# Will this change to a Trainium2 kernel pass its check?

The kernel runs 3 model parts in a row (dcn, ernie, nllbd) on the 8 cores of one Trainium2 chip. It is written with Tile and Bass and kept as a source tree under src/, which a build step joins into one file. The check builds it, runs it in the instruction-level simulator with the race detector on, and compares the outputs with a reference. The source before the change passes.

## The change

~~~diff
--- a/src/ernie/config.py
+++ b/src/ernie/config.py
@@ -9,7 +9,6 @@
     "ernie_w_k": (None, "core_a"),
     "ernie_w_v": (None, "core_a"),
     "ernie_w_o": (ALL, None),
-    "ernie_w_down": (ALL, None),
     "ernie_w_gate": (None, ALL),
     "ernie_w_up": (None, ALL),
 }
--- /dev/null
+++ b/src/ernie/down_b.py
@@ -0,0 +1,16 @@
+from src.common.layout import chunk_columns
+PIECES = 4
+def piece(k, w, n, bank):
+    per, last = 24 // PIECES, 23
+    hid, t = k["hid_allB"], w.own
+    with k.section(f"down B{n}", w.chain) as s:
+        for kk in range(per * n, per * n + per):
+            weight, at = (k["wd_a"], kk) if kk < 20 else (k["wd_b"], kk - 20)
+            act = hid[:, kk // 3, kk % 3 * t : kk % 3 * t + t]
+            for c in range(8):
+                mm = k.nc.tensor.matmul(
+                    bank[:, c * t : c * t + t], lhsT=weight[:, at, chunk_columns(c)], rhs=act, start=kk == 0 and c == 0, stop=kk == last and c == 7
+                )
+        ready = s.PE.mark(mm)
+        s.done(ready, hid, bank, *([k["wd_a"], k["wd_b"]] if n == PIECES - 1 else [k["wd_a"]]))
+
--- a/src/ernie/mlp.py
+++ b/src/ernie/mlp.py
@@ -23,6 +23,10 @@
         s.wait(k.dve, turned)
         gated = s.DVE.mark(nc.vector.scalar_tensor_tensor(g[:, :], th[:, :], 1.0, gate, ADD, MUL))
         s.wait(k.dve, gated)
-        done = s.DVE.mark(nc.vector.scalar_tensor_tensor(hid[:, m, :], g[:, :], 0.5, up, MUL, MUL))
+        if w.name == "A":
+            out, hidden, other = hid[:, m, :], g[:, :], up
+        else:
+            out, hidden, other = hid[:, :, m, :], *(ap.rearrange("p (r t) -> p r t", r=8) for ap in (g[:, :], up))
+        done = s.DVE.mark(nc.vector.scalar_tensor_tensor(out, hidden, 0.5, other, MUL, MUL))
         s.done(done, hid, th, g, gate, up)
 
--- a/src/ernie/plan.py
+++ b/src/ernie/plan.py
@@ -10,7 +10,7 @@
             ("w_o", "a_qkv", "n_mlp", [128, 2, 1024], BF),
             ("w_gate", "a_qkv", "end", [128, 8, 384], BF),
             ("w_up", "a_qkv", "end", [128, 8, 384], BF),
-            ("w_down", "a_qkv", "end", [128, 3, 1024], BF),
+            ("w_down", "a_qkv", "a_mlp", [128, 3, 1024], BF),
         ),
         (
             KEEP,
@@ -23,6 +23,11 @@
         (
             0,
             ("root1B", "end", "end", [128, 4, 1024], BF),
+        ),
+        (0, ("wd_a", "n_mlp", "n_mlp", [128, 20, 1024], BF)),
+        (
+            W,
+            ("wd_b", "n_mlp", "n_mlp", [128, 4, 1024], BF),
         ),
     )
 def wave_a():
@@ -74,7 +79,7 @@
     at = lambda kb: B_WORK + int(kb * KB)
     return blocks(
         (at(0), ("sq_yB", "a_o", "a_o", [128, 8, 512], BF)),
-        (at(0), *((f"shareB{i}", "n_self", "n_mlp", [128, 8, 4, 64], BF) for i in range(2))),
+        (at(0), *((f"shareB{i}", "n_self", "n_self", [128, 8, 4, 64], BF) for i in range(2))),
         (
             at(8),
             ("rstdB", "a_o", "a_down", [128, 512], F32),
@@ -82,7 +87,7 @@
             *((f"rawB{i}", "a_o", "a_down", [128, 512], BF) for i in range(3)),
             ("prodB", "a_o", "a_down", [128, 2, 512], BF),
         ),
-        (at(8), *((f"partsB{i}", "n_self", "end", [128, 8, 256], BF) for i in range(2))),
+        (at(8), *((f"partsB{i}", "n_self", "n_cross", [128, 8, 256], BF) for i in range(2))),
         (
             at(21),
             ("qB", "a_qkv", "n_self", [128, 2, 512], BF),
@@ -106,7 +111,8 @@
             ("h2B", "n_cross", "n_cross", [128, 8, 64], BF),
         ),
         (at(27), *((f"{n}B{i}", "n_mlp", "n_mlp", [128, 512], F32) for n in ("th", "g") for i in range(2))),
-        (at(22), ("hidB", "n_cross", "n_mlp", [128, 3, 512], BF)),
+        (at(22), ("hidB", "n_mlp", "n_mlp", [128, 8, 3, 64], BF)),
+        (at(8), ("hid_allB", "n_mlp", "n_mlp", [128, 8, 192], BF)),
         (at(16), ("y1B", "end", "end", [128, 8, 64], BF), ("rows1B", "end", "end", [64, 1024], BF)),
     )
 def plan():
--- a/src/ernie/tokens.py
+++ b/src/ernie/tokens.py
@@ -37,8 +37,8 @@
         s.done(scaled, x1, h2, r)
 def down_residual(k, w, bank):
     nc, x1, y1 = k.nc, k["x1" + w.name], k["y1" + w.name]
-    with k.section(f"y1 {w.name}", w.chain, ["ident"]) as s:
-        wide = sum_parts(k, w, s, bank)
+    with k.section(f"y1 {w.name}", w.chain, ["ident"] if w.name == "A" else []) as s:
+        wide = sum_parts(k, w, s, bank) if w.name == "A" else bank[:, : 8 * w.own].rearrange("p (c t) -> p c t", c=8)
         if w.name == "A":
             odd = s.DVE.mark(nc.vector.tensor_tensor(k["odd"][:, :, :], wide[:, :, 1::2], x1[:, :, 1::2], ADD))
             s.done(odd, k["odd"])
--- a/src/ernie/wave_b.py
+++ b/src/ernie/wave_b.py
@@ -1,7 +1,7 @@
 from src.common import exchange
 from src.common.views import flat, heads, own_tokens
 from src.dcn import output
-from src.ernie import attend_b, mlp, project, share, tokens
+from src.ernie import attend_b, down_b, mlp, project, share, tokens
 from src.ernie.config import A, B
 def projections(k, rank):
     def scales():
@@ -57,8 +57,11 @@
     return {f"r{wave.name}{pair}": one(wave, pair) for wave in (A, B) for pair in range(4)}
 def last(k):
     tokens.down_residual(k, B, k.bank(2))
-    tokens.rows(k, B, k.bank(2))
+    tokens.rows(k, B, k.bank(3))
+def down(k):
+    pieces = {f"d{n}": lambda n=n: down_b.piece(k, B, n, k.bank(2)) for n in range(down_b.PIECES)}
+    return pieces | opening(exchange.swap, k, "hid_allB", lambda: heads(k["hidB"]), "d")
 def pieces(k, rank):
     out = projections(k, rank) | attention(k) | shared(k, "o", "mix W_o B", "w_o", "mixB") | residual(k)
-    return out | rows_of_y0(k) | feed_forward(k) | shared(k, "d", "hid W_down B", "w_down", "hidB") | {"y1": lambda: last(k)}
+    return out | rows_of_y0(k) | feed_forward(k) | down(k) | {"y1": lambda: last(k)}
 
--- a/src/ernie/weights.py
+++ b/src/ernie/weights.py
@@ -1,3 +1,4 @@
+import concourse.bass as bass
 from concourse import mybir
 from src.common.layout import mapped_rows, plain_rows
 MUL = mybir.AluOpType.mult
@@ -8,8 +9,12 @@
     return k[name], [(k[name][:, :, :], plain_rows(k.ins["ernie_" + name]))]
 def attention(k):
     return [mapped(k, name) for name in ("w_q", "w_k", "w_v")]
-def others(k):
-    return [plain(k, "w_o"), mapped(k, "w_gate"), mapped(k, "w_up"), plain(k, "w_down")]
+def others(k, rank):
+    down = k.ins["ernie_w_down"][bass.ds(rank * 384, 384), :]
+    return [plain(k, "w_o"), mapped(k, "w_gate"), mapped(k, "w_up"), (k["w_down"], [(k["w_down"][:, :, :], plain_rows(down))])]
+def all_of_down(k):
+    part = lambda t, at, j: (t[:, at : at + 2, :], plain_rows(k.ins["ernie_w_down"][j * 128 : j * 128 + 256, :]))
+    return [(k["wd_a"], [part(k["wd_a"], j, j) for j in range(0, 20, 2)]), (k["wd_b"], [part(k["wd_b"], j, 20 + j) for j in (0, 2)])]
 def fold_in(k, s, name, gain, landed=()):
     w = k[name]
     for mark in landed:
--- a/src/schedule.py
+++ b/src/schedule.py
@@ -24,7 +24,7 @@
         tables.append(table)
     return Kernel(tc, ins, outs, Arena(tc, [dcn_plan.plan(), ernie_plan.plan(), nllbd_plan.plan(), constants, *tables], STAGES, TOTAL))
 def stream_on(k, stream):
-    stream.issue("ernie", weights.others(k), 2)
+    stream.issue("ernie", weights.others(k, stream.rank), 2)
     stream.issue("nllbd", [nllbd_weights.loads(k, name) for name in ("n_qkv", "n_cq", "n_o", "n_co", "n_up", "n_down")], 1)
 def between(k, stream, sums):
     k.at("a_qkv")
@@ -82,7 +82,7 @@
         send([k["rows1A"][:, :]])
     beside("s5 s6 s7 rA2")
     return root0, root1
-def nllbd(k, beside, root0, root1):
+def nllbd(k, stream, beside, root0, root1):
     mixed, b_v = k["n_mix_all"][:, :, :], k["n_bias"][:, V : V + 1]
     k.at("n_self")
     state.start(k)
@@ -110,6 +110,7 @@
         k.sp.dma_start(k.outs[1][0:256, :].rearrange("(r t) f -> r t f", r=8), root1[:, :, :])
     state.project(k, "xn1", "xn0", "n_co", (0, 1), 12)
     k.at("n_mlp")
+    stream.issue("w_down", weights.all_of_down(k))
     state.centred(k, "xn0", 0)
     beside("g0")
     with exchange.swap(k, k["n_parts"][:, :, :], "a1") as send:
@@ -118,12 +119,12 @@
         beside("u0 g1 a0")
         nllbd_mlp.share(k, "xn0", (0, 1))
         send(k["n_part"][:, :, :])
-    beside("u1 g2 a1 u2 a2")
+    beside("u1 g2 a1 u2 open_d a2 send_d rB3")
     root = k["root2"][:, :, :]
     with exchange.gather(k, root, "a0") as send:
         nllbd_mlp.finish(k, (0, 1))
         send(k["y2rows"][:, :])
-    beside("open_dx d0 rB3 d1 d2 send_dx open_dy d3 d4 send_dy")
+    beside("d0 d1 d2 d3")
     nllbd_mlp.order(k)
     k.sp.dma_start(k.outs[2][:, :], k["y2out"][:, :])
     k.at("end")
@@ -157,7 +158,7 @@
         def beside(names):
             for name in names.split():
                 pieces.pop(name.replace("_", " "))()
-        nllbd(k, beside, *ernie(k, stream, beside))
+        nllbd(k, stream, beside, *ernie(k, stream, beside))
         finish(k, beside)
         assert not pieces, pieces
     k.arena.close()
~~~

## Review

The change replaces the shared W_down B product by a full product over loaded wd_a and wd_b after a swap of hidB. Which files of the source tree place memory, issue loads and run exchanges, by their names?

~~~text
$ wc -l src/*
     1 src/NAME
   206 src/build.py
    60 src/common/arena.py
    31 src/common/columns.py
    38 src/common/consts.py
    60 src/common/exchange.py
    20 src/common/kernel.py
     7 src/common/layout.py
    24 src/common/norm.py
    34 src/common/order.py
    21 src/common/pairs.py
    12 src/common/softmax.py
    27 src/common/stream.py
     9 src/common/views.py
     5 src/common/warm.py
     8 src/dcn/config.py
    71 src/dcn/cross.py
    30 src/dcn/deep.py
    17 src/dcn/flow.py
    95 src/dcn/layers.py
    59 src/dcn/load.py
    59 src/dcn/norm.py
    54 src/dcn/output.py
    28 src/dcn/plan.py
    58 src/ernie/attend_a.py
    65 src/ernie/attend_b.py
    29 src/ernie/config.py
    27 src/ernie/mlp.py
   113 src/ernie/plan.py
   120 src/ernie/project.py
    43 src/ernie/share.py
    22 src/ernie/tables.py
    57 src/ernie/tokens.py
    63 src/ernie/wave_b.py
    23 src/ernie/weights.py
     9 src/main.py
   116 src/nllbd/attend.py
    11 src/nllbd/config.py
    40 src/nllbd/memory.py
    73 src/nllbd/mlp.py
    62 src/nllbd/plan.py
    51 src/nllbd/state.py
    39 src/nllbd/weights.py
   163 src/schedule.py
  2160 total
~~~

The listing named src/ernie/plan.py at 113 lines, which the change edits in five places. Which tiles lie at the offsets KEEP, W and B_WORK, and from which stage until which stage do they live?

~~~text
$ cat -n src/ernie/plan.py | sed -n '1,80p'
1	from src.common.arena import BF, F32, KB, blocks
2	W, B_WORK, A_WORK, KEEP = 64 * KB, 94 * KB, 142 * KB, 175 * KB
3	def weights():
4	    return blocks(
5	        (
6	            W,
7	            ("w_q", "dcn", "a_mlp", [128, 8, 256], BF),
8	            ("w_k", "dcn", "a_mlp", [128, 8, 128], BF),
9	            ("w_v", "dcn", "a_mlp", [128, 8, 128], BF),
10	            ("w_o", "a_qkv", "n_mlp", [128, 2, 1024], BF),
11	            ("w_gate", "a_qkv", "end", [128, 8, 384], BF),
12	            ("w_up", "a_qkv", "end", [128, 8, 384], BF),
13	            ("w_down", "a_qkv", "end", [128, 3, 1024], BF),
14	        ),
15	        (
16	            KEEP,
17	            ("tab", "dcn", "a_o", [128, 2, 768], BF),
18	            ("y_allA", "start", "n_self", [128, 8, 256], BF),
19	            ("y_allB", "a_qkv", "end", [128, 8, 512], BF),
20	        ),
21	        (A_WORK, ("turn_rows", "start", "dcn", [128, 2, 6, 64], BF), ("turn_dup", "start", "dcn", [128, 2, 6, 64, 2], BF)),
22	        (198 * KB, *((f"rows0_{i}", "a_o", "end", [128, 1024], BF) for i in range(2))),
23	        (
24	            0,
25	            ("root1B", "end", "end", [128, 4, 1024], BF),
26	        ),
27	    )
28	def wave_a():
29	    at = lambda kb: A_WORK + int(kb * KB)
30	    return blocks(
31	        (
32	            at(0),
33	            ("kA", "a_qkv", "n_self", [128, 256], BF),
34	            ("vA", "a_qkv", "n_self", [128, 2, 128], BF),
35	            ("qA", "a_qkv", "a_attn", [128, 2, 256], BF),
36	            ("x0A", "a_qkv", "a_o", [128, 8, 32], BF),
37	            ("x1A", "a_o", "a_down", [128, 8, 32], F32),
38	            ("partsA", "a_attn", "a_down", [128, 8, 256], BF),
39	            ("h2_allA", "a_o", "a_mlp", [128, 8, 256], BF),
40	        ),
41	        (
42	            at(12),
43	            ("sq_yA", "a_qkv", "a_qkv", [128, 8, 256], BF),
44	            ("rstdA", "a_qkv", "a_qkv", [128, 256], F32),
45	            ("csA", "a_qkv", "a_qkv", [128, 2, 256], BF),
46	            ("rawA", "a_qkv", "a_qkv", [128, 3, 256], BF),
47	            ("vTA", "a_qkv", "a_qkv", [128, 256], BF),
48	            ("prodA", "a_qkv", "a_qkv", [128, 6, 256], BF),
49	        ),
50	        (
51	            at(12),
52	            ("pA", "a_attn", "a_attn", [128, 768], BF),
53	            ("pTA", "a_attn", "a_attn", [128, 768], BF),
54	            ("statA", "a_attn", "a_attn", [128, 2, 4], F32),
55	            ("mixA", "a_attn", "a_attn", [128, 2, 256], BF),
56	        ),
57	        (
58	            at(17),
59	            ("shareA", "a_attn", "a_mlp", [128, 8, 8, 32], BF),
60	            ("sqA", "a_o", "a_o", [128, 8, 32], BF),
61	            ("rA", "a_o", "a_o", [128, 32], F32),
62	            ("h2A", "a_o", "a_o", [128, 8, 32], BF),
63	            *((f"{n}A{i}", "a_mlp", "a_mlp", [128, 256], F32) for n in ("th", "g") for i in range(2)),
64	            ("hidA", "a_mlp", "a_mlp", [128, 3, 256], BF),
65	        ),
66	        (
67	            at(30),
68	            ("y1A", "a_down", "end", [128, 8, 32], BF),
69	            ("odd", "a_down", "a_down", [128, 8, 16], BF),
70	            ("rows1A", "a_down", "end", [32, 1024], BF),
71	        ),
72	    )
73	def wave_b():
74	    at = lambda kb: B_WORK + int(kb * KB)
75	    return blocks(
76	        (at(0), ("sq_yB", "a_o", "a_o", [128, 8, 512], BF)),
77	        (at(0), *((f"shareB{i}", "n_self", "n_mlp", [128, 8, 4, 64], BF) for i in range(2))),
78	        (
79	            at(8),
80	            ("rstdB", "a_o", "a_down", [128, 512], F32),
~~~

The weights block puts w_q, w_k, w_v at W until a_mlp. The changed wd_a takes 20*1024*2 bytes, 40 KB, at offset 0. Hazards named: wd_a or wd_b over live tiles, hid_allB over partsB or remote writes, swap landing early, bank 2, semaphore counts. hidB itself is now swapped, into hid_allB. How do swap and gather open their exchange and place the slots R?

~~~text
$ cat -n src/common/exchange.py | sed -n '1,60p'
1	from contextlib import contextmanager
2	from concourse import mybir
3	from concourse.replica_groups import CoreAddress, get_dma_mask_from_physical, logical_to_physical_core_id
4	from concourse.tile import Entry
5	GROUP = [list(range(8))]
6	ARMS = 128
7	POOL, SP = mybir.EngineType.Pool, mybir.EngineType.SP
8	def rank_of(arm):
9	    return arm.logical % 8
10	def route(arm, rank):
11	    here = arm.pa.phys
12	    there = logical_to_physical_core_id(arm.logical - rank_of(arm) + rank)
13	    to, mask = CoreAddress.from_physical(there), get_dma_mask_from_physical(here, there)
14	    return dict(pid=to.pnc, routing_id=to.rid, dma_engine_mask=mask), bin(mask).count("1")
15	def entry(hearers):
16	    table = {}
17	    for core in range(ARMS):
18	        here, chip = logical_to_physical_core_id(core), core - core % 8
19	        row = []
20	        for rank in hearers(core % 8):
21	            there = logical_to_physical_core_id(chip + rank)
22	            mask = get_dma_mask_from_physical(here, there)
23	            row.append((there, (mask & -mask).bit_length() - 1))
24	        table[here] = tuple(row)
25	    return Entry(first=tuple(table[here] for here in range(ARMS)))
26	@contextmanager
27	def opened(k, dst, stream, send, entry=None):
28	    outs = dst if isinstance(dst, list) else [dst]
29	    with k.tc.collective(entry=entry, replica_groups=GROUP, shared_outs=outs, sems=1, stream=stream) as cc:
30	        yield lambda src: send(cc, dst, src)
31	def pair(k, dst, stream="pair"):
32	    def send(cc, dst, src):
33	        (arrived,) = cc.sems
34	        for arm in k.tc.SwitchCoreId([POOL], n=ARMS):
35	            to, engines = route(arm, rank_of(arm) ^ 1)
36	            cc.remote_dma(dst, src, remote_sem=arrived, **to)
37	        cc.wait_inc(arrived, engines, acquire=[dst])
38	    return opened(k, dst, stream, send, entry(lambda rank: [rank ^ 1]))
39	def broadcast(cc, dst, src, **pattern):
40	    (arrived,) = cc.sems
41	    cc.wait_inc(arrived, cc.remote_dma_broadcast_einops(dst, src, remote_sem=arrived, **pattern), acquire=[dst])
42	def gather(k, dst, stream):
43	    return opened(k, dst, stream, lambda cc, dst, src: broadcast(cc, dst, src, repeat="R p f -> S p R f"))
44	def swap(k, dst, stream):
45	    return opened(k, dst, stream, lambda cc, dst, src: broadcast(cc, dst, src, rearrange="R p S f -> S p R f"))
46	def to_root(k, dsts, stream, slot=lambda dst, r: dst[r]):
47	    def send(cc, dsts, sources):
48	        (arrived,) = cc.sems
49	        for arm in k.tc.SwitchCoreId([POOL], n=ARMS):
50	            to, _ = route(arm, 0)
51	            for dst, src in zip(dsts, sources):
52	                cc.remote_dma(slot(dst, rank_of(arm)), src, remote_sem=arrived, **to)
53	            if rank_of(arm) == 0:
54	                total = len(dsts) * sum(bin(get_dma_mask_from_physical(logical_to_physical_core_id(arm.logical + r), arm.pa.phys)).count("1") for r in range(8))
55	                cc.wait_inc(arrived, total, acquire=dsts)
56	    return opened(k, dsts, stream, send, entry(lambda rank: range(1, 8) if rank == 0 else []))
57	def on_root(k):
58	    for arm in k.tc.SwitchCoreId([SP], n=ARMS):
59	        if rank_of(arm) == 0:
60	            yield arm
~~~

Memory is placed by offset with stages, and the new pieces list their tiles in done of a section. How does a section order later users of the same bytes?

~~~text
$ cat -n src/common/order.py | sed -n '1,34p'
1	ENGINES = ("pe", "act", "dve", "pool", "sp")
2	class Line:
3	    def __init__(self, tc, name):
4	        self.name, self.sem, self.count = name, tc.alloc_semaphore(name), 0
5	    def mark(self, inst, by=1):
6	        inst.then_inc(self.sem, by)
7	        self.count += by
8	        return self, self.count
9	class Section:
10	    def __init__(self, k, name, lines, reads):
11	        self.k, self.name, self.lines, self.reads = k, name, lines, reads
12	        self.listed, self.waited = {}, {}
13	        for engine in ENGINES:
14	            setattr(self, engine.upper(), lines[engine])
15	    def __enter__(self):
16	        assert not any(line.count for line in self.k.every_line), "sections do not nest"
17	        self.critical = self.k.tc.tile_critical(name=self.name, done=self.listed)
18	        self.critical.__enter__()
19	        return self
20	    def wait(self, engine, mark):
21	        line, value = mark
22	        if self.waited.get((id(engine), line.name), 0) < value:
23	            self.waited[id(engine), line.name] = value
24	            engine.wait_ge(line.sem, value)
25	    def done(self, mark, *tensors):
26	        line, value = mark
27	        whole = [getattr(t, "tensor", t).ap() for t in tensors]
28	        self.listed.setdefault((line.sem, value), []).extend(whole)
29	    def __exit__(self, *failure):
30	        for line in self.k.every_line:
31	            if line.count:
32	                self.listed.setdefault((line.sem, line.count), []).extend((self.k[t] if isinstance(t, str) else t).ap() for t in self.reads)
33	                line.count = 0
34	        return self.critical.__exit__(*failure)
~~~

The new tile wd_a covers 0 to 40 KB in n_mlp and wd_b covers 64 to 72 KB, so the other plans matter. Which nllbd tiles lie in those bytes, and from which stage until which stage?

~~~text
$ cat -n src/nllbd/plan.py | sed -n '1,62p'
1	from src.common.arena import BF, F32, KB, blocks
2	STATE = [128, 8, 96]
3	def plan():
4	    return blocks(
5	        (
6	            0,
7	            ("n_cq", "a_qkv", "n_cross", [128, 1, 8, 128], BF),
8	            ("n_qkv", "a_qkv", "n_self", [128, 3, 8, 128], BF),
9	            ("n_o", "a_qkv", "n_self", [128, 8, 1024], BF),
10	            ("n_co", "a_qkv", "n_cross", [128, 8, 1024], BF),
11	            ("n_up", "a_qkv", "n_mlp", [128, 8, 512], BF),
12	            ("n_down", "a_qkv", "n_mlp", [128, 4, 1024], BF),
13	        ),
14	        (
15	            190 * KB,
16	            ("mem_rows", "dcn", "a_qkv", [128, 3, 1024], BF),
17	        ),
18	        (165 * KB, ("n_kv", "dcn", "a_attn", [128, 2, 8, 128], BF)),
19	        (169 * KB, ("memT", "a_qkv", "a_attn", [128, 8, 384], BF)),
20	        (
21	            196 * KB,
22	            ("n_ck", "a_qkv", "n_cross", [128, 384], BF),
23	            ("n_cv", "a_qkv", "n_cross", [128, 3, 128], BF),
24	            ("n_bias", "a_down", "n_mlp", [128, 8], F32),
25	            ("n_q", "a_qkv", "n_cross", [128, 2, 96], BF),
26	        ),
27	        (
28	            155 * KB,
29	            ("xn0", "n_self", "n_mlp", STATE, F32),
30	            ("xn1", "n_self", "n_mlp", STATE, F32),
31	            ("n_cent", "n_self", "n_mlp", STATE, BF),
32	            ("n_t", "n_self", "n_mlp", [128, 4, 96], F32),
33	            ("n_vT", "n_self", "n_self", [128, 96], BF),
34	            ("n_xb", "n_self", "n_mlp", STATE, BF),
35	            ("n_sq", "n_self", "n_mlp", STATE, BF),
36	        ),
37	        (
38	            60 * KB,
39	            ("x3_all", "a_down", "n_mlp", [128, 8, 128], BF),
40	            ("n_mix_all", "a_down", "n_cross", [128, 8, 96], BF),
41	        ),
42	        (
43	            167 * KB + 512,
44	            ("n_p", "n_self", "n_cross", [96, 2, 384], BF),
45	            ("n_pT", "n_self", "n_cross", [128, 6, 96], BF),
46	            ("n_k", "n_self", "n_self", [128, 96], BF),
47	            ("n_v", "n_self", "n_self", [96, 128], BF),
48	            ("n_stat", "n_self", "n_cross", [96, 4], F32),
49	            ("n_mix", "n_self", "n_cross", [128, 96], BF),
50	            ("n_r", "n_self", "n_mlp", [128, 96], F32),
51	        ),
52	        (
53	            144 * KB,
54	            ("n_parts", "n_mlp", "n_mlp", STATE, BF),
55	            ("n_hid", "n_mlp", "n_mlp", [128, 4, 96], BF),
56	            ("n_part", "n_mlp", "n_mlp", STATE, BF),
57	            ("y2T", "n_mlp", "n_mlp", [128, 96], BF),
58	            ("y2rows", "n_mlp", "n_mlp", [96, 128], BF),
59	            ("root2", "n_mlp", "end", [96, 8, 128], BF),
60	            ("y2out", "n_mlp", "end", [96, 1024], BF),
61	        ),
62	    )
~~~

The plans show n_cq to n_co filling 0 to 40 KB only until n_cross and n_up starting at 40 KB. Pieces d0 to d3 set start only for kk 0, c 0 and stop only for kk 23, c 7, while the eight column ranges share bank 2. Which documentation lines on the start flag of a matmul say whether the first write of columns c 1 to 7 overwrites or adds to old contents?

~~~text
$ grep -rnE 'start=|start flag|has_written|accumulation group|zero region|pending.?zero' docs
(library or docs, not printed)
~~~

The PSUM page says that on TRN2 a matmul with start clears the bits of its 2 KiB bank in the 32-partition quadrants it writes; the products here write all 128 partitions, so the single start at kk 0, c 0 makes later first writes overwrite, and only bank 2 is written by d0 to d3. A section lists done marks, opens through tile_critical and ends by resetting each line's count to 0. Where do the docs explain tile_critical with done and its semaphores?

~~~text
$ grep -rnE 'tile_critical|done=' docs
(library or docs, not printed)
~~~

The docs grep pointed to docs/trainium-docs/programming-models/02-tile.md lines 118 to 160. What does done= guarantee for entry waits and for a semaphore shared by two sections while readers remain?

~~~text
$ cat -n docs/trainium-docs/programming-models/02-tile.md | sed -n '116,172p'
(library or docs, not printed)
~~~

For a section with done=, the Tile page says that a listed semaphore is counted until the context closes, and that accesses to tensors which alloc_sbuf_tensor_at placed on shared bytes under different names are ordered at the section's edges; reuse of bytes 0 to 40 KB is ordered if the arena places its tiles that way. The open index questions are heads in src/common/views.py and plain_rows in src/common/layout.py. What do the lines of views.py do with a four-axis tile?

~~~text
$ grep -rnE . src/common/views.py
1:import concourse.bass as bass
2:def flat(t):
3:    return t[:, :, :].rearrange("p a b -> p (a b)")
4:def heads(t):
5:    return t[:, :, :, :].rearrange("p a b c -> p a (b c)")
6:def own_tokens(k, rank, w):
7:    y = k["y_all" + w.name][:, :, :].rearrange("p (q h) (c t) -> p q h c t", h=2, c=4)
8:    out = k["x0" + w.name][:, :, :].rearrange("p (h c) t -> p h c t", h=2).unsqueeze(1)
9:    k.sp.dma_start(out, y[:, bass.ds(rank // 2, 1), :, :, bass.ds(rank % 2 * w.own, w.own)])
~~~

The layout file has seven lines and holds plain_rows and chunk_columns. Does plain_rows split rows as chunk times 128 plus partition, which fixes the index kk of wd_a against hid_allB?

~~~text
$ cat -n src/common/layout.py | sed -n '1,7p'
1	def chunk_columns(c, first=0):
2	    at = first + 512 * (c // 4)
3	    return slice(at + c % 4, at + 512, 4)
4	def mapped_rows(w):
5	    return [(slice(4 * h, 4 * h + 4), w[512 * h : 512 * h + 512, :].rearrange("(p c) m -> p c m", c=4)) for h in range(w.shape[0] // 512)]
6	def plain_rows(w):
7	    return w.rearrange("(k p) m -> p k m", p=128)
~~~

heads and plain_rows fit the index kk = 3R + m. A working counterpart could settle the order: n_o seems loaded whole while heads are gathered by R. How does src/nllbd/weights.py load n_o and n_co?

~~~text
$ grep -rnE 'n_o|n_co|plain_rows|mapped_rows|ins\[|w_o\b|w_co\b' src/nllbd
src/nllbd/plan.py:9:            ("n_o", "a_qkv", "n_self", [128, 8, 1024], BF),
src/nllbd/plan.py:10:            ("n_co", "a_qkv", "n_cross", [128, 8, 1024], BF),
src/nllbd/memory.py:8:    return rows, [(rows[:, :, :], k.ins["nllbd_mem"].rearrange("(i p) f -> p i f", p=128))]
src/nllbd/weights.py:2:from src.common.layout import mapped_rows, plain_rows
src/nllbd/weights.py:8:        return t, [(t[:, i, chunks, :], source) for i, n in enumerate(names) for chunks, source in mapped_rows(k.ins["nllbd_w_" + n])]
src/nllbd/weights.py:9:    w = k.ins["nllbd_w_" + first.removeprefix("n_")]
src/nllbd/weights.py:11:        return t, [(t[:, chunks, :], source) for chunks, source in mapped_rows(w)]
src/nllbd/weights.py:13:    return t, [(t[:, j : j + 2, :], plain_rows(w[j * 128 : j * 128 + 256, :])) for j in range(0, chunks, 2)]
~~~

The consumer side of that counterpart is state.project in src/nllbd/state.py, called with n_co in src/schedule.py. Does its chunk index kk pair slot R of n_mix_all with row block R?

~~~text
$ cat -n src/nllbd/state.py | sed -n '28,51p'
28	    return exp
29	def add_bias(k, x, bias):
30	    nc, t, b = k.nc, k[x], k.column[bias]
31	    with k.section(f"add {bias}", reads=["v1_cols"]) as s:
32	        s.done(s.DVE.mark(nc.vector.tensor_tensor(t[:, :, :], t[:, :, :], b[:, :].unsqueeze(2).broadcast_to([128, 8, N]), ADD)), t)
33	def project(k, x, new, w, banks, wait):
34	    nc, mix, old, out, xb = k.nc, k["n_mix_all"], k[x], k[new], k["n_xb"]
35	    with k.section(f"project {w}", reads=["ident"]) as s:
36	        warm(k, k.bank(banks[0]), wait)
37	        for half in range(2):
38	            bank = k.bank(banks[half])
39	            for j in range(4):
40	                c = 4 * half + j
41	                for kk in range(8):
42	                    mm = nc.tensor.matmul(bank[:, j * N : j * N + N], lhsT=k[w][:, kk, chunk_columns(c)], rhs=mix[:, kk, :], start=kk == 0, stop=kk == 7)
43	            ready = s.PE.mark(mm)
44	            cs = slice(4 * half, 4 * half + 4)
45	            s.wait(k.dve, ready)
46	            added = s.DVE.mark(nc.vector.tensor_tensor(out[:, cs, :], bank[:, : 4 * N].rearrange("p (c t) -> p c t", c=4), old[:, cs, :], ADD))
47	            s.wait(k.act, added)
48	            copied = s.ACT.mark(nc.scalar.copy(xb[:, cs, :], out[:, cs, :]))
49	            s.done(added, bank, out, old)
50	        s.done(ready, k[w], mix)
51	        s.done(copied, xb, out)
~~~

The state.project lines pair slot R of n_mix_all with chunk R of its weight, as for n_co, and weights.py line 13 loads such weights by plain_rows. No deciding mismatch was found in the lines read. What does the check give on the changed kernel?

## Verdict

1. The change loads all of w_down into wd_a and wd_b in n_mlp, swaps hidB into hid_allB, and accumulates 24 chunks in bank 2 instead of swapping partial sums.
2. Memory: wd_a takes 20*1024*2 bytes, 0 to 40 KB. n_cq and n_co end there in n_cross, n_qkv and n_o in n_self, and n_up begins at 40 KB. wd_b takes W, whose w_q, w_k, w_v end in a_mlp. hid_allB follows partsB0, now ended in n_cross. By the Tile page (lines 151 to 154), the edges of a section with done= order accesses to tensors that alloc_sbuf_tensor_at placed on shared bytes under different names; order.py lists the tiles in done.
3. Semaphores: listed semaphores are counted on, so the late reader of n_down keeps its value.
4. Bank 2: one start clears the whole bank's bits; later first writes overwrite. y1's DVE read gets its wait from Tile.
5. Index: heads gives (m t), the swap gives R, so kk = 3R + m. The n_co product pairs slot R with row block R in the passing kernel, which supports this order.
6. Still open: the handshake behind opened for hid_allB, not read in the library, and the dynamic row slice rearranged on its own axis. Both likely hold. The row order weighed most and comes out right.

Forecast: passes.

## The check

~~~text
tile_stack_dcn_ernie_nllbd.py: 43 modules, 2031 lines
Relative error of output 0 in the simulator: 2.633e-03
Relative error of output 1 in the simulator: 4.353e-03
Relative error of output 2 in the simulator: 5.528e-03
1 passed
~~~

## What the pass rests on

The check passed with relative errors 2.633e-03, 4.353e-03 and 5.528e-03. The value by which piece d3 releases bank 2 is a candidate for what safety rests on, since y1 lost its own wait for B. Where does down_b place its mark against its last matmul, and which tiles does it list?

~~~text
$ cat -n src/ernie/down_b.py | sed -n '1,16p'
1	from src.common.layout import chunk_columns
2	PIECES = 4
3	def piece(k, w, n, bank):
4	    per, last = 24 // PIECES, 23
5	    hid, t = k["hid_allB"], w.own
6	    with k.section(f"down B{n}", w.chain) as s:
7	        for kk in range(per * n, per * n + per):
8	            weight, at = (k["wd_a"], kk) if kk < 20 else (k["wd_b"], kk - 20)
9	            act = hid[:, kk // 3, kk % 3 * t : kk % 3 * t + t]
10	            for c in range(8):
11	                mm = k.nc.tensor.matmul(
12	                    bank[:, c * t : c * t + t], lhsT=weight[:, at, chunk_columns(c)], rhs=act, start=kk == 0 and c == 0, stop=kk == last and c == 7
13	                )
14	        ready = s.PE.mark(mm)
15	        s.done(ready, hid, bank, *([k["wd_a"], k["wd_b"]] if n == PIECES - 1 else [k["wd_a"]]))
~~~

Those lines put the mark at line 14 after both loops, so it rests on the last matmul, and line 15 lists bank 2, hid_allB and the weights under it. down_residual has no wait on PE for B in its own section. Does the check fail, and by which message, when that mark sits on the first matmul of each piece?

The change drops the wait of DVE on PE inside section y1 B, so the read of bank 2 rests on the value that piece d3 lists for the bank at line 15 of down_b.py. The mark at line 14 sits on the last of the piece's 6*8 matmuls. Set on the first one instead, the same count is reached with 47 matmuls of d3 outstanding. Of d3, Tile's wait for y1's DVE read then covers only that first matmul, and the DVE addition reads bank 2 unordered with the later PE writes.

~~~diff
--- a/src/ernie/down_b.py
+++ b/src/ernie/down_b.py
@@ -11,6 +11,7 @@
                 mm = k.nc.tensor.matmul(
                     bank[:, c * t : c * t + t], lhsT=weight[:, at, chunk_columns(c)], rhs=act, start=kk == 0 and c == 0, stop=kk == last and c == 7
                 )
-        ready = s.PE.mark(mm)
+                if kk == per * n and c == 0:
+                    ready = s.PE.mark(mm)
         s.done(ready, hid, bank, *([k["wd_a"], k["wd_b"]] if n == PIECES - 1 else [k["wd_a"]]))
 
~~~

The build likely succeeds. The simulator's race detector likely reports a RaceCondition, most likely between a matmul of section down B3 writing bank 2 and the DVE tensor_tensor of section y1 B that reads it.

~~~text
tile_stack_dcn_ernie_nllbd.py: 43 modules, 2032 lines
E   concourse.bass_interp.WorkerRaceCondition: Worker process crashed during simulation: 1 (exit code 1)
E   Worker 1 raised bass_rust.PsumBankConflict: PSUM bank conflict (core 0): DVE READ(bank2) and the earlier PE WRITE(bank2) both use PSUM bank 2, partitions 0-31, and nothing orders them: the earlier instruction is PE instruction #1554 and engine DVE is only synchronized with PE instructions through #1507. Two engines may not access one 2048-byte PSUM bank within the same 32-partition quadrant at the same time, reads included and whether or not their bytes overlap (here partitions 0-127 on PE and 0-127 on DVE): the bank is one single-ported RAM per partition and the hardware does not arbitrate. On trn2 the NEFF runs to completion and NRT reports TRAINIUM_NC_ERROR_TYPE_PSUM_COLLISION (NRT_EXEC_COMPLETED_WITH_ERR, code 1004), a colliding read can return corrupted data and a colliding Activation or DVE write is mostly dropped; measured for every pairing of a PE write, an Activation read or write and a DVE read or write in one block, clean across quadrants and across banks. Order the two with a semaphore wait, or put them on different banks. (neuron-cc's scheduler fences such pairs, in 
E   Prior Instruction I-5909 :  PE Matmult out=[dt.float32@bank2_set+448:[[512, 128], [1, 64]]] in=[dt.bfloat16@timed_kernel/hid_allB_5652_set+1472:[[1536, 128], [1, 64]], dt.bfloat16@timed_kernel/wd_b_5390_set+3587:[[4096, 128], [4, 128]]] start_tensor_calc=False stop_tensor_calc=True tile_size=(128, 128) tile_position=(0, 0)  layer=timed_kernel
E   Current Instruction I-5925 : DVE TensorTensor wait:S[side_pe]>=75 out=[dt.bfloat16@timed_kernel/y1B_5922_set:[[512, 128], [1, 512]]] in=[dt.float32@bank2_set:[[512, 128], [1, 512]], dt.float32@timed_kernel/x1B_5083_set:[[512, 128], [1, 512]]] op=AluOpType.add  update:S[side_dve]++1 layer=timed_kernel
E   Prior WRITE AP: PhysicalAccessPattern(ap=[[512, 128], [1, 64]], offset=448, dtype=dt.float32, dynamic_ap_info=None, memref='bank2', memsetref='bank2_set', shape_register=None, bass_ap=None)
E   Current READ AP: PhysicalAccessPattern(ap=[[512, 128], [1, 512]], offset=0, dtype=dt.float32, dynamic_ap_info=None, memref='bank2', memsetref='bank2_set', shape_register=None, bass_ap=None)
E   Prior Instruction Traceback:
E     File "test_sim_stack_dcn_ernie_nllbd.py", line 1161, in test_tile_stack_dcn_ernie_nllbd
E       _rtest()
E     File "test_sim_stack_dcn_ernie_nllbd.py", line 867, in test_tile_stack_dcn_ernie_nllbd
E       _ret = tile_stack_dcn_ernie_nllbd_kernel(tc, ins, outs)
E     File "src/main.py:9, in tile_stack_dcn_ernie_nllbd_kernel
E       schedule__run(tc, ins, outs)
E     File "src/schedule.py:161, in schedule__run
E       schedule__nllbd(k, stream, beside, *schedule__ernie(k, stream, beside))
E     File "src/schedule.py:127, in schedule__nllbd
E       beside("d0 d1 d2 d3")
E     File "src/schedule.py:160, in beside
E       pieces.pop(name.replace("_", " "))()
E     File "src/ernie/wave_b.py:62, in <lambda>
E       pieces = {f"d{n}": lambda n=n: ernie_down_b__piece(k, ernie_config__B, n, k.bank(2)) for n in range(ernie_down_b__PIECES)}
E     File "src/ernie/down_b.py:11, in ernie_down_b__piece
E       mm = k.nc.tensor.matmul(
E   Current Instruction Traceback:
E     File "test_sim_stack_dcn_ernie_nllbd.py", line 1161, in test_tile_stack_dcn_ernie_nllbd
E       _rtest()
E     File "test_sim_stack_dcn_ernie_nllbd.py", line 867, in test_tile_stack_dcn_ernie_nllbd
E       _ret = tile_stack_dcn_ernie_nllbd_kernel(tc, ins, outs)
E     File "src/main.py:9, in tile_stack_dcn_ernie_nllbd_kernel
E       schedule__run(tc, ins, outs)
E     File "src/schedule.py:162, in schedule__run
E       schedule__finish(k, beside)
E     File "src/schedule.py:144, in schedule__finish
E       beside("y1")
E     File "src/schedule.py:160, in beside
E       pieces.pop(name.replace("_", " "))()
E     File "src/ernie/wave_b.py:66, in <lambda>
E       return out | ernie_wave_b__rows_of_y0(k) | ernie_wave_b__feed_forward(k) | ernie_wave_b__down(k) | {"y1": lambda: ernie_wave_b__last(k)}
E     File "src/ernie/wave_b.py:59, in ernie_wave_b__last
E       ernie_tokens__down_residual(k, ernie_config__B, k.bank(2))
E     File "src/ernie/tokens.py:45, in ernie_tokens__down_residual
E       added = s.DVE.mark(nc.vector.tensor_tensor(y1[:, :, :], wide, x1[:, :, :], ernie_tokens__ADD))
1 failed
~~~

## Why

In the changed kernel, piece d3 in src/ernie/down_b.py marks its last matmul and lists bank 2 under that mark. For B, section y1 no longer calls sum_parts, so its DVE addition relies on the listed value, and this version passed. The try put the mark on each piece's first matmul, and worker 1 raised PsumBankConflict: the addition waited for side_pe >= 75, which synchronized DVE with PE only through #1507, while d3's last matmul, #1554, wrote bank 2 with nothing ordering the two. The runs do not isolate the reuse of bytes by wd_a, the swap into hid_allB or the row order.

In these runs, y1 B's read of bank 2 held when ordered behind the last matmul into the bank before it, and failed when ordered behind only the first matmul of d3.

Read before the verdict: src/ernie/plan.py:1-80, src/common/exchange.py:1-60, src/common/order.py:1-34, src/nllbd/plan.py:1-62, docs/trainium-docs/programming-models/02-tile.md:116-172, src/common/layout.py:1-7, src/nllbd/state.py:28-51.
